# Will this change to a Trainium2 kernel pass its check?

The kernel runs 3 model parts in a row (ast, sdxl, stablelm) on the 8 cores of one Trainium2 chip. It is written with Tile and Bass and kept as a source tree under src/, which a build step joins into one file. The check builds it, runs it in the instruction-level simulator with the race detector on, and compares the outputs with a reference. The source before the change passes.

## The change

~~~diff
--- a/src/ast/attention.py
+++ b/src/ast/attention.py
@@ -20,18 +20,19 @@
     with Section(env, f"a{i}_attention") as s:
         banks = Banks(env)
         made, columns = {}, [slice(j * PART, (j + 1) * PART) for j in range(3)]
-        jobs = [Job(weight, columns[j], 2 + 2 * j, lambda token, j=j: made.update({j: token})) for j in range(3)]
+        jobs = [Job(weight, columns[j], bank, lambda token, j=j: made.update({j: token})) for j, bank in enumerate((4, 6, 2))]
         products.run(s, banks, source.group, jobs, products.halves(cfg.COLS))
         env.stream.signal()
-        keys = [qkv.key(s, banks, 2, rows, slot, made[0], cols.col("b_k", i, rows)) for slot, rows in enumerate((LOW, HIGH))]
-        queries = [qkv.query(s, banks, 4, rows, unit, half, made[1], cols.col("b_q", i, rows)) for unit, rows, half in ((0, LOW, 0), (1, LOW, 1), (2, HIGH, None))]
-        banks.release(2, 2, *keys)
-        banks.release(4, 2, *queries)
+        keys = [qkv.key(s, banks, 4, rows, slot, made[0], cols.col("b_k", i, rows)) for slot, rows in enumerate((LOW, HIGH))]
+        queries = [qkv.query(s, banks, 6, rows, unit, half, made[1], cols.col("b_q", i, rows)) for unit, rows, half in ((0, LOW, 0), (1, LOW, 1), (2, HIGH, None))]
+        banks.release(4, 2, *keys)
+        banks.release(6, 2, *queries)
         units = [Unit(u, slot, outs[u], (queries[u],), (keys[slot],), ()) for u, slot in enumerate((0, 0, 1))]
         s.finish_all(made[2], weight, *source.every)
         work = Attention(s, banks, units)
-        work.ahead(0, *range(6))
-        ready = qkv.value(s, banks, 6, PART, slice(0, 2), made[2], env.tile("vt0"), cols.col("b_v", i))
+        work.ahead(0, 0)
+        ready = qkv.value(s, banks, 2, PART, slice(0, 2), made[2], env.tile("vt0"), 7, cols.col("b_v", i))
+        work.ahead(0, 1, 2)
         for unit in units:
             unit.ready_v = ready
         work.run()
--- a/src/common/qkv.py
+++ b/src/common/qkv.py
@@ -17,18 +17,18 @@
     if bias is None:
         return s.do("dve", env.nc.vector.tensor_scalar_mul, out, src, SCALE, needs=(made,))
     return s.do("dve", env.nc.vector.tensor_scalar, out=out, in0=src, scalar1=bias, scalar2=SCALE, op0=ALU.add, op1=ALU.mult, needs=(made,))
-def value(s, banks, bank, rows, slots, made, vt, bias=None):
-    env, blocks = s.env, TOKENS // PART
-    half = blocks // 2
+def value(s, banks, bank, rows, slots, made, vt, spare, bias=None):
+    env, half = s.env, TOKENS // PART // 2
     flat = evacuate(s, wide(vt[:rows, :]), pair(banks, bank, slice(0, rows)), bias, made)
+    banks.release(bank, 2, flat)
+    out = banks.flat(spare)[:, : half * rows].rearrange("p (b n) -> p b n", n=rows)
     tokens = []
     for i in (0, 1):
-        out = banks.flat(bank + i)[:, : half * rows].rearrange("p (b n) -> p b n", n=rows)
         for b in range(half):
             at = (i * half + b) * PART
-            turned = s.matmul(out[:, b, :], vt[:rows, at : at + PART], env.tile("ident")[:rows, :rows], needs=(flat,), mark=b == half - 1)
+            turned = s.matmul(out[:, b, :], vt[:rows, at : at + PART], env.tile("ident")[:rows, :rows], needs=(flat, *banks.needs(spare)), mark=b == half - 1)
         dst = env.tile("v")[:, i * half : (i + 1) * half, slots, :HEAD]
         tokens.append(s.do("act", env.nc.scalar.copy, dst, out.rearrange("p b (n e) -> p b n e", e=HEAD), needs=(turned,)))
-        banks.release(bank + i, 1, tokens[-1])
+        banks.release(spare, 1, tokens[-1])
     return tokens
 
--- a/src/common/units.py
+++ b/src/common/units.py
@@ -10,7 +10,6 @@
         for b in (
             Buffer(f"weights{i}", [PART, BLOCKS, UNIT], BF16, first, last),
             Buffer(f"rinv{i}", [HEAD, UNIT], F32, first, last),
-            Buffer(f"peaks{i}", [PART, CUTS, 2], F32, first, last),
             Buffer(f"neg{i}", [PART, 8], BF16, first, last),
         )
     ]
@@ -23,26 +22,25 @@
         self.row, self.weighed, self.summed, self.mixed = {}, {}, {}, {}
     def work(self, name, i):
         return self.env.tile(f"{name}{i % BUFS}")
-    def score(self, i, t):
-        s, u, half, bank = self.s, self.units[i], TOKENS // 2, t % 2
-        (b, h), out = divmod(t, 2), self.banks.flat(bank)[:, :half]
-        q, k = self.env.tile("q")[:, u.unit, b * PART : (b + 1) * PART], self.env.tile("k")[:, u.slot, h * half : (h + 1) * half]
-        made = s.matmul(out, q, k, needs=(*u.ready_q, *u.ready_k, *self.banks.needs(bank)), mark=True)
-        self.peak = s.do("dve", self.env.nc.vector.tensor_reduce, out=self.work("peaks", i)[:, b, h : h + 1], in_=out, axis=AXIS.X, op=ALU.max, needs=(made,))
-        self.banks.release(bank, 1, self.peak)
-    def combine(self, i):
-        out, peaks = self.work("neg", i)[:, :CUTS], self.work("peaks", i)[:]
-        self.least = self.s.do("dve", self.env.nc.vector.tensor_reduce, out=out, in_=peaks, axis=AXIS.X, op=ALU.max, negate=True, needs=(self.peak,))
+    def score(self, i, b):
+        s, u, half, bank = self.s, self.units[i], TOKENS // 2, (CUTS * i + b) % 2 * 2
+        q, k, out = self.env.tile("q")[:, u.unit, b * PART : (b + 1) * PART], self.env.tile("k")[:, u.slot, :], self.banks.view(bank, 2)[:, :, :half]
+        needs = (*u.ready_q, *u.ready_k, *self.banks.needs(bank, 2))
+        for h in (0, 1):
+            made = s.matmul(out[:, h, :], q, k[:, h * half : (h + 1) * half], needs=needs, mark=h == 1)
+        least = self.work("neg", i)[:, b : b + 1]
+        self.least = s.do("dve", self.env.nc.vector.tensor_reduce, out=least, in_=out, axis=AXIS.XY, op=ALU.max, negate=True, needs=(made,))
+        self.banks.release(bank, 2, self.least)
     def turn(self, i):
         s, env, bank = self.s, self.env, 6 + i % 2
         neg, row = self.work("neg", i), self.banks.flat(bank)[:1, :UNIT]
         needs = (self.least, *self.banks.needs(bank))
         for b in range(CUTS):
             turned = s.matmul(row[:, b * PART : (b + 1) * PART], neg[:, b : b + 1], env.tile("ident")[:], needs=needs, mark=b == CUTS - 1)
-        self.row[i] = s.do("act", env.nc.scalar.copy, env.tile("q")[HEAD : HEAD + 1, self.units[i].unit, :], row, needs=(turned,))
+        self.row[i] = s.do("dve", env.nc.vector.tensor_copy, env.tile("q")[HEAD : HEAD + 1, self.units[i].unit, :], row, needs=(turned,))
         self.banks.release(bank, 1, self.row[i])
     def weigh(self, i, j):
-        s, u, bank = self.s, self.units[i], 2 + j % 2 * 2
+        s, u, bank = self.s, self.units[i], 4
         out, k = self.banks.view(bank, 2)[:, :, :UNIT], self.env.tile("k")[:, u.slot, :]
         for n in (0, 1):
             at = (2 * j + n) * PART
@@ -56,10 +54,12 @@
         pairs = [(v[:, b, u.slot, :], weights[:, b, :]) for b in (2 * j, 2 * j + 1)]
         needs = (self.weighed[i, j], *u.ready_v, *(self.banks.needs(bank) if j == 0 else ()))
         self.summed[i] = s.accumulate(out, pairs, needs, j == 0, 2 * j + 2 == BLOCKS, 2 * j + 2 == BLOCKS)
+    def log(self, i):
+        sums, needs = self.banks.flat(6 + i % 2)[HEAD:, :UNIT], (self.summed[i], self.mixed.get(i - BUFS))
+        self.logs = self.s.do("act", self.env.nc.scalar.activation, self.work("rinv", i)[:], sums, ACT.Ln, needs=needs)
     def invert(self, i):
-        s, rinv, sums = self.s, self.work("rinv", i), self.banks.flat(6 + i % 2)
-        log = s.do("act", self.env.nc.scalar.activation, rinv[:], sums[HEAD:, :UNIT], ACT.Ln, needs=(self.summed[i], self.mixed.get(i - BUFS)))
-        self.inverse = s.do("act", self.env.nc.scalar.activation, rinv[:], rinv[:], ACT.Exp, scale=-1.0, needs=(log,))
+        rinv = self.work("rinv", i)[:]
+        self.inverse = self.s.do("act", self.env.nc.scalar.activation, rinv, rinv, ACT.Exp, scale=-1.0, needs=(self.logs,))
     def divide(self, i):
         s, by_core, bank = self.s, "p (s t) -> p s t", 6 + i % 2
         sums, inverse = (ap.rearrange(by_core, t=HALF) for ap in (self.banks.flat(bank)[:HEAD, :UNIT], self.work("rinv", i)[:]))
@@ -69,32 +69,32 @@
         s.finish(out, self.mixed[i])
     def ahead(self, i, *blocks):
         if i < len(self.units):
-            for t in blocks:
-                self.score(i, t)
+            for b in blocks:
+                self.score(i, b)
     def run(self):
         n = len(self.units)
-        self.follow(0)
+        self.turn(0)
+        self.ahead(1, 0)
         for i in range(n):
             self.weigh(i, 0)
+            if i:
+                self.sum(i - 1, 2)
+                self.log(i - 1)
+            self.ahead(i + 1, 1)
             self.weigh(i, 1)
-            self.ahead(i + 1, 2)
+            self.sum(i, 0)
             if i:
                 self.invert(i - 1)
+            self.ahead(i + 1, 2)
+            self.weigh(i, 2)
+            if i + 1 < n:
+                self.turn(i + 1)
+            if i:
                 self.divide(i - 1)
-            self.sum(i, 0)
-            self.ahead(i + 1, 3)
-            self.weigh(i, 2)
             self.sum(i, 1)
-            self.ahead(i + 1, 4)
-            self.sum(i, 2)
-            self.ahead(i + 1, 5)
-            if i + 1 < n:
-                self.follow(i + 1)
+            self.ahead(i + 2, 0)
+        self.sum(n - 1, 2)
+        self.log(n - 1)
         self.invert(n - 1)
         self.divide(n - 1)
-    def follow(self, i):
-        self.combine(i)
-        self.ahead(i + 1, 0)
-        self.turn(i)
-        self.ahead(i + 1, 1)
 
--- a/src/sdxl/attention.py
+++ b/src/sdxl/attention.py
@@ -23,21 +23,21 @@
         made = {}
         def job(j, bank, rows=PART):
             return Job(weight, slice(j * PART, j * PART + rows), bank, lambda token: made.update({j: token}))
-        products.run(s, banks, source.group, [job(0, 2), job(1, 4), job(2, 6)], products.halves(cfg.COLS))
+        products.run(s, banks, source.group, [job(0, 4), job(1, 6), job(2, 2)], products.halves(cfg.COLS))
         env.stream.signal()
-        keys = [qkv.key(s, banks, bank, rows, slot, made[j]) for slot, (j, bank, rows) in enumerate(((0, 2, LOW), (0, 2, HIGH), (2, 6, LOW)))]
-        places = ((1, 4, LOW, 0), (1, 4, LOW, 1), (1, 4, HIGH, 0), (1, 4, HIGH, 1), (2, 6, HIGH, None))
+        keys = [qkv.key(s, banks, bank, rows, slot, made[j]) for slot, (j, bank, rows) in enumerate(((0, 4, LOW), (0, 4, HIGH), (2, 2, LOW)))]
+        places = ((1, 6, LOW, 0), (1, 6, LOW, 1), (1, 6, HIGH, 0), (1, 6, HIGH, 1), (2, 2, HIGH, None))
         queries = [qkv.query(s, banks, bank, rows, unit, half, made[j]) for unit, (j, bank, rows, half) in enumerate(places)]
-        banks.release(2, 2, keys[1])
-        banks.release(4, 2, queries[3])
-        banks.release(6, 2, keys[2], queries[4])
+        banks.release(4, 2, keys[1])
+        banks.release(6, 2, queries[3])
+        banks.release(2, 2, keys[2], queries[4])
         units = [Unit(u, slot, outs[u], (queries[u],), (keys[slot],), ()) for u, slot in enumerate(UNIT_SLOTS)]
         work = Attention(s, banks, units)
-        beside = iter([lambda t=t: work.ahead(0, t, t + 1) for t in (0, 2, 4)])
-        products.run(s, banks, source.group, [job(3, 2), job(4, 4, HEAD)], [range(cfg.COLS)], beside=beside)
-        s.finish_all(made[4], weight, *source.every)
-        ready = qkv.value(s, banks, 2, PART, slice(0, 2), made[3], env.tile("vt0"))
-        ready += qkv.value(s, banks, 4, HEAD, slice(2, 3), made[4], env.tile("vt1"))
+        beside = iter([lambda b=b: work.ahead(0, b) for b in range(3)])
+        products.run(s, banks, source.group, [job(4, 6, HEAD), job(3, 4)], [range(cfg.COLS)], beside=beside)
+        s.finish_all(made[3], weight, *source.every)
+        ready = qkv.value(s, banks, 6, HEAD, slice(2, 3), made[4], env.tile("vt1"), 7)
+        ready += qkv.value(s, banks, 4, PART, slice(0, 2), made[3], env.tile("vt0"), 7)
         for unit in units:
             unit.ready_v = ready
         work.run()
~~~

## Review

The diff rewrites the class Attention in src/common/units.py: scores now take bank pairs 0-1 and 2-3, weigh moves to bank 4 and the peaks buffer goes. This look asks which lines around the hunks decide the bank of each matmul and the needs of each engine step before the change.

~~~text
$ cat -n src/common/units.py | sed -n '1,80p'
1	from src.common.arena import Buffer
2	from src.common.heads import HALF, UNIT
3	from src.common.shapes import ACT, ALU, AXIS, BF16, F32, HEAD, PART, TOKENS
4	BUFS = 2
5	BLOCKS, CUTS = TOKENS // PART, UNIT // PART
6	def buffers(first, last):
7	    return [
8	        b
9	        for i in range(BUFS)
10	        for b in (
11	            Buffer(f"weights{i}", [PART, BLOCKS, UNIT], BF16, first, last),
12	            Buffer(f"rinv{i}", [HEAD, UNIT], F32, first, last),
13	            Buffer(f"peaks{i}", [PART, CUTS, 2], F32, first, last),
14	            Buffer(f"neg{i}", [PART, 8], BF16, first, last),
15	        )
16	    ]
17	class Unit:
18	    def __init__(self, unit, slot, out, ready_q, ready_k, ready_v):
19	        self.unit, self.slot, self.out, self.ready_q, self.ready_k, self.ready_v = unit, slot, out, ready_q, ready_k, ready_v
20	class Attention:
21	    def __init__(self, s, banks, units):
22	        self.s, self.env, self.banks, self.units = s, s.env, banks, units
23	        self.row, self.weighed, self.summed, self.mixed = {}, {}, {}, {}
24	    def work(self, name, i):
25	        return self.env.tile(f"{name}{i % BUFS}")
26	    def score(self, i, t):
27	        s, u, half, bank = self.s, self.units[i], TOKENS // 2, t % 2
28	        (b, h), out = divmod(t, 2), self.banks.flat(bank)[:, :half]
29	        q, k = self.env.tile("q")[:, u.unit, b * PART : (b + 1) * PART], self.env.tile("k")[:, u.slot, h * half : (h + 1) * half]
30	        made = s.matmul(out, q, k, needs=(*u.ready_q, *u.ready_k, *self.banks.needs(bank)), mark=True)
31	        self.peak = s.do("dve", self.env.nc.vector.tensor_reduce, out=self.work("peaks", i)[:, b, h : h + 1], in_=out, axis=AXIS.X, op=ALU.max, needs=(made,))
32	        self.banks.release(bank, 1, self.peak)
33	    def combine(self, i):
34	        out, peaks = self.work("neg", i)[:, :CUTS], self.work("peaks", i)[:]
35	        self.least = self.s.do("dve", self.env.nc.vector.tensor_reduce, out=out, in_=peaks, axis=AXIS.X, op=ALU.max, negate=True, needs=(self.peak,))
36	    def turn(self, i):
37	        s, env, bank = self.s, self.env, 6 + i % 2
38	        neg, row = self.work("neg", i), self.banks.flat(bank)[:1, :UNIT]
39	        needs = (self.least, *self.banks.needs(bank))
40	        for b in range(CUTS):
41	            turned = s.matmul(row[:, b * PART : (b + 1) * PART], neg[:, b : b + 1], env.tile("ident")[:], needs=needs, mark=b == CUTS - 1)
42	        self.row[i] = s.do("act", env.nc.scalar.copy, env.tile("q")[HEAD : HEAD + 1, self.units[i].unit, :], row, needs=(turned,))
43	        self.banks.release(bank, 1, self.row[i])
44	    def weigh(self, i, j):
45	        s, u, bank = self.s, self.units[i], 2 + j % 2 * 2
46	        out, k = self.banks.view(bank, 2)[:, :, :UNIT], self.env.tile("k")[:, u.slot, :]
47	        for n in (0, 1):
48	            at = (2 * j + n) * PART
49	            made = s.matmul(out[:, n, :], k[:, at : at + PART], self.env.tile("q")[:, u.unit, :], needs=(self.row[i], *self.banks.needs(bank, 2)), mark=n == 1)
50	        token = s.do("act", self.env.nc.scalar.activation, self.work("weights", i)[:, 2 * j : 2 * j + 2, :], out, ACT.Exp, needs=(made, self.summed.get(i - BUFS)))
51	        self.weighed[i, j] = token
52	        self.banks.release(bank, 2, token)
53	    def sum(self, i, j):
54	        s, u, bank = self.s, self.units[i], 6 + i % 2
55	        out, v, weights = self.banks.flat(bank)[:, :UNIT], self.env.tile("v"), self.work("weights", i)
56	        pairs = [(v[:, b, u.slot, :], weights[:, b, :]) for b in (2 * j, 2 * j + 1)]
57	        needs = (self.weighed[i, j], *u.ready_v, *(self.banks.needs(bank) if j == 0 else ()))
58	        self.summed[i] = s.accumulate(out, pairs, needs, j == 0, 2 * j + 2 == BLOCKS, 2 * j + 2 == BLOCKS)
59	    def invert(self, i):
60	        s, rinv, sums = self.s, self.work("rinv", i), self.banks.flat(6 + i % 2)
61	        log = s.do("act", self.env.nc.scalar.activation, rinv[:], sums[HEAD:, :UNIT], ACT.Ln, needs=(self.summed[i], self.mixed.get(i - BUFS)))
62	        self.inverse = s.do("act", self.env.nc.scalar.activation, rinv[:], rinv[:], ACT.Exp, scale=-1.0, needs=(log,))
63	    def divide(self, i):
64	        s, by_core, bank = self.s, "p (s t) -> p s t", 6 + i % 2
65	        sums, inverse = (ap.rearrange(by_core, t=HALF) for ap in (self.banks.flat(bank)[:HEAD, :UNIT], self.work("rinv", i)[:]))
66	        out = self.units[i].out
67	        self.mixed[i] = s.do("dve", self.env.nc.vector.tensor_tensor, out=out[:], in0=sums, in1=inverse, op=ALU.mult, needs=(self.inverse,))
68	        self.banks.release(bank, 1, self.mixed[i], self.inverse)
69	        s.finish(out, self.mixed[i])
70	    def ahead(self, i, *blocks):
71	        if i < len(self.units):
72	            for t in blocks:
73	                self.score(i, t)
74	    def run(self):
75	        n = len(self.units)
76	        self.follow(0)
77	        for i in range(n):
78	            self.weigh(i, 0)
79	            self.weigh(i, 1)
80	            self.ahead(i + 1, 2)
~~~

Lines 36-43 and 63-68 answer it: turn and divide of unit i take bank 6 + i % 2, and turn waits on banks.needs. The diff puts turn(i + 1) before divide(i - 1), on one bank. Other candidates: score pairs, the spare bank, and self.least. This look asks whether the lines from 80 on ran divide before that turn.

~~~text
$ cat -n src/common/units.py | sed -n '74,110p'
74	    def run(self):
75	        n = len(self.units)
76	        self.follow(0)
77	        for i in range(n):
78	            self.weigh(i, 0)
79	            self.weigh(i, 1)
80	            self.ahead(i + 1, 2)
81	            if i:
82	                self.invert(i - 1)
83	                self.divide(i - 1)
84	            self.sum(i, 0)
85	            self.ahead(i + 1, 3)
86	            self.weigh(i, 2)
87	            self.sum(i, 1)
88	            self.ahead(i + 1, 4)
89	            self.sum(i, 2)
90	            self.ahead(i + 1, 5)
91	            if i + 1 < n:
92	                self.follow(i + 1)
93	        self.invert(n - 1)
94	        self.divide(n - 1)
95	    def follow(self, i):
96	        self.combine(i)
97	        self.ahead(i + 1, 0)
98	        self.turn(i)
99	        self.ahead(i + 1, 1)
~~~

The lines of units.py read before left open what banks.needs and banks.release keep for a bank. This look follows those two names from the diff and asks where the class Banks and its methods are defined, and which other callers of Banks stand in src.

~~~text
$ grep -rnE 'class Banks|def (needs|release|flat|view|pair|wide|evacuate)|Banks\(' src
src/sdxl/mlp.py:20:        banks = Banks(env)
src/sdxl/attention.py:22:        banks = Banks(env)
src/common/products.py:25:def pair(banks, bank, rows):
src/common/products.py:27:def wide(ap):
src/common/banks.py:4:class Banks:
src/common/banks.py:8:    def view(self, bank, count=1):
src/common/banks.py:13:    def flat(self, bank):
src/common/banks.py:15:    def needs(self, bank, count=1):
src/common/banks.py:17:    def release(self, bank, count, *tokens):
src/common/softmax.py:28:def wide_scores(env, rows, lhs, rhs, pieces, size):
src/common/qkv.py:8:def evacuate(s, out, src, bias, *needs):
src/ast/mlp.py:20:        banks = Banks(env)
src/ast/attention.py:21:        banks = Banks(env)
src/build.py:175:    def needs(a, b, seen):  # whether loading a needs b loaded first
src/stablelm/attention.py:23:        banks = Banks(env)
src/stablelm/attention.py:37:        banks = Banks(env)
~~~

Lines 81-83 and 91-92 answer it: invert and divide of i - 1 came before follow(i + 1) with its turn. The grep puts class Banks at src/common/banks.py:4, with needs at 15 and release at 17. This look asks whether needs knows a reader that is issued later.

~~~text
$ cat -n src/common/banks.py | sed -n '1,30p'
1	from src.common.shapes import F32, PART
2	TILES = ((0, 2), (2, 2), (4, 2), (6, 2))
3	COLUMNS = 512
4	class Banks:
5	    def __init__(self, env):
6	        self.tiles = [(first, count, env.arena.banks(first, [PART, count, COLUMNS], F32)) for first, count in TILES]
7	        self.free = [()] * 8
8	    def view(self, bank, count=1):
9	        for first, n, tile in self.tiles:
10	            if first <= bank and bank + count <= first + n:
11	                return tile[:, bank - first : bank - first + count, :]
12	        raise AssertionError((bank, count))
13	    def flat(self, bank):
14	        return self.view(bank)[:, 0, :]
15	    def needs(self, bank, count=1):
16	        return [token for i in range(bank, bank + count) for token in self.free[i]]
17	    def release(self, bank, count, *tokens):
18	        for i in range(bank, bank + count):
19	            self.free[i] = tokens
~~~

Lines 15-19 answer it: needs returns the tokens of the latest release, so a divide issued later is unknown to turn. The calls s.do, s.matmul and s.finish run on the object s, which src/ast/attention.py makes with Section. Does src/common/section.py, beside banks.py, show how needs become waits and in which order?

~~~text
$ cat -n src/common/section.py | sed -n '1,80p'
1	ENGINES = ("pe", "act", "dve", "pool")
2	class Token:
3	    def __init__(self, engine, value):
4	        self.engine, self.value = engine, value
5	class Semaphores:
6	    def __init__(self, env, sets=2):
7	        self.sets = [{e: env.tc.alloc_semaphore(f"section{i}_{e}") for e in ENGINES} for i in range(sets)]
8	        self.turn = 0
9	    def take(self):
10	        self.turn += 1
11	        return self.sets[self.turn % len(self.sets)]
12	class Section:
13	    def __init__(self, env, name):
14	        self.env, self.name, self.sems = env, name, env.semaphores.take()
15	        nc = env.nc
16	        self.queues = {"pe": nc.tensor, "act": nc.scalar, "dve": nc.vector, "pool": nc.gpsimd}
17	        self.count, self.seen, self.early = dict.fromkeys(ENGINES, 0), {}, {}
18	        self.used = {e: {} for e in ENGINES}
19	        self.unmarked = False
20	    def __enter__(self):
21	        self.done = {}
22	        self.body = self.env.tc.tile_critical(name=self.name, done=self.done)
23	        self.body.__enter__()
24	        return self
25	    def __exit__(self, *error):
26	        assert error[0] or not self.unmarked, f"{self.name}: the last matmul does not count"
27	        for engine in ENGINES:
28	            tiles = [t for name, t in self.used[engine].items() if name not in self.early]
29	            if self.count[engine]:
30	                self.done.setdefault((self.sems[engine], self.count[engine]), []).extend(t[:] for t in tiles)
31	        for tile, tokens in self.early.values():
32	            for token in tokens:
33	                self.done.setdefault((self.sems[token.engine], token.value), []).append(tile[:])
34	        return self.body.__exit__(*error)
35	    def finish(self, tile, *tokens):
36	        self.early[tile[:].tensor.name] = (tile, tokens)
37	    def finish_all(self, token, *tiles):
38	        for tile in tiles:
39	            self.finish(tile, token)
40	    def need(self, engine, *tokens):
41	        for token in tokens:
42	            if token is not None and self.seen.get((engine, token.engine), 0) < token.value:
43	                self.queues[engine].wait_ge(self.sems[token.engine], token.value)
44	                self.seen[engine, token.engine] = token.value
45	    def touch(self, engine, aps):
46	        for ap in aps:
47	            name = getattr(getattr(ap, "tensor", None), "name", None)
48	            if name in self.env.arena.by_tensor:
49	                self.used[engine][name] = self.env.arena.by_tensor[name]
50	    def mark(self, engine, instruction):
51	        instruction.then_inc(self.sems[engine], 1)
52	        self.count[engine] += 1
53	        return Token(engine, self.count[engine])
54	    def do(self, engine, call, *args, needs=(), **kwargs):
55	        if engine == "pool" and self.count[engine]:
56	            needs = (*needs, Token(engine, self.count[engine]))
57	        self.need(engine, *needs)
58	        self.touch(engine, (*args, *kwargs.values()))
59	        return self.mark(engine, call(*args, **kwargs))
60	    def matmul(self, out, lhs, rhs, start=True, stop=True, needs=(), mark=False):
61	        self.need("pe", *needs)
62	        self.touch("pe", (out, lhs, rhs))
63	        instruction = self.env.nc.tensor.matmul(out, lhsT=lhs, rhs=rhs, start=start, stop=stop)
64	        self.unmarked = not mark
65	        return self.mark("pe", instruction) if mark else None
66	    def accumulate(self, out, pairs, needs=(), start=True, stop=True, mark=True):
67	        last, token = len(pairs) - 1, None
68	        for i, (lhs, rhs) in enumerate(pairs):
69	            token = self.matmul(out, lhs, rhs, start and i == 0, stop and i == last, needs if i == 0 else (), mark and i == last)
70	        return token
~~~

Section lines 40-44 and 54-65 answer it: waits come from the tokens passed as needs, to which a pool step adds pool's own last token, and Section issues steps in call order. This look goes back to the diff, which adds a parameter to qkv.value and drops peaks, combine and follow: does any caller or reader in src still use the old forms?

~~~text
$ grep -rnE 'qkv\.value|value\(s|peaks|combine|follow\(|Attention\(|invert\(|divide\(|\"neg|vt0|vt1' src
src/sdxl/attention.py:35:        work = Attention(s, banks, units)
src/sdxl/attention.py:39:        ready = qkv.value(s, banks, 2, PART, slice(0, 2), made[3], env.tile("vt0"))
src/sdxl/attention.py:40:        ready += qkv.value(s, banks, 4, HEAD, slice(2, 3), made[4], env.tile("vt1"))
src/common/units.py:13:            Buffer(f"peaks{i}", [PART, CUTS, 2], F32, first, last),
src/common/units.py:14:            Buffer(f"neg{i}", [PART, 8], BF16, first, last),
src/common/units.py:31:        self.peak = s.do("dve", self.env.nc.vector.tensor_reduce, out=self.work("peaks", i)[:, b, h : h + 1], in_=out, axis=AXIS.X, op=ALU.max, needs=(made,))
src/common/units.py:33:    def combine(self, i):
src/common/units.py:34:        out, peaks = self.work("neg", i)[:, :CUTS], self.work("peaks", i)[:]
src/common/units.py:35:        self.least = self.s.do("dve", self.env.nc.vector.tensor_reduce, out=out, in_=peaks, axis=AXIS.X, op=ALU.max, negate=True, needs=(self.peak,))
src/common/units.py:38:        neg, row = self.work("neg", i), self.banks.flat(bank)[:1, :UNIT]
src/common/units.py:59:    def invert(self, i):
src/common/units.py:63:    def divide(self, i):
src/common/units.py:76:        self.follow(0)
src/common/units.py:82:                self.invert(i - 1)
src/common/units.py:83:                self.divide(i - 1)
src/common/units.py:92:                self.follow(i + 1)
src/common/units.py:93:        self.invert(n - 1)
src/common/units.py:94:        self.divide(n - 1)
src/common/units.py:95:    def follow(self, i):
src/common/units.py:96:        self.combine(i)
src/common/qkv.py:20:def value(s, banks, bank, rows, slots, made, vt, bias=None):
src/ast/attention.py:32:        work = Attention(s, banks, units)
src/ast/attention.py:34:        ready = qkv.value(s, banks, 6, PART, slice(0, 2), made[2], env.tile("vt0"), cols.col("b_v", i))
src/stablelm/causal.py:22:        neg = self.work("neg", i)[:size, b : b + 1]
src/stablelm/causal.py:29:            turned = s.matmul(row[:, at : at + size], self.work("neg", i)[:size, b : b + 1], self.ident[:size, :size], needs=needs, mark=b == len(ROWS) - 1)
src/stablelm/causal.py:54:    def divide(self, i):
src/stablelm/causal.py:64:    def follow(self, i):
src/stablelm/causal.py:70:        self.follow(0)
src/stablelm/causal.py:74:                self.divide(i - 1)
src/stablelm/causal.py:78:                self.follow(i + 1)
src/stablelm/causal.py:79:        self.divide(len(self.outs) - 1)
~~~

The grep answers it: qkv.value is called at ast/attention.py:34 and sdxl/attention.py:39-40, all rewritten by the diff, and peaks stays in units.py. This look follows the diff into qkv.py, with the spare bank: what do key, query and evacuate read and return, and is the q row above HEAD set by query before a score?

~~~text
$ cat -n src/common/qkv.py | sed -n '1,34p'
1	from src.common.gathered import GROUP
2	from src.common.heads import HALF, SCALE
3	from src.common.products import pair, wide
4	from src.common.shapes import ACT, ALU, HEAD, PART, SHARD, TOKENS
5	def key(s, banks, bank, rows, slot, made, bias=None):
6	    out = wide(s.env.tile("k")[:HEAD, slot, :])
7	    return evacuate(s, out, pair(banks, bank, rows), bias, made)
8	def evacuate(s, out, src, bias, *needs):
9	    if bias is None:
10	        return s.do("act", s.env.nc.scalar.copy, out, src, needs=needs)
11	    return s.do("act", s.env.nc.scalar.activation, out, src, ACT.Identity, bias=bias, needs=needs)
12	def query(s, banks, bank, rows, unit, half, made, bias=None):
13	    env = s.env
14	    out = env.tile("q")[:HEAD, unit, :].rearrange("p (g r t) -> p g r t", r=GROUP, t=HALF)
15	    src = pair(banks, bank, rows).rearrange("p g (r t) -> p g r t", t=SHARD)
16	    src = env.columns(src, env.odd * HALF, HALF) if half is None else src[..., half * HALF : (half + 1) * HALF]
17	    if bias is None:
18	        return s.do("dve", env.nc.vector.tensor_scalar_mul, out, src, SCALE, needs=(made,))
19	    return s.do("dve", env.nc.vector.tensor_scalar, out=out, in0=src, scalar1=bias, scalar2=SCALE, op0=ALU.add, op1=ALU.mult, needs=(made,))
20	def value(s, banks, bank, rows, slots, made, vt, bias=None):
21	    env, blocks = s.env, TOKENS // PART
22	    half = blocks // 2
23	    flat = evacuate(s, wide(vt[:rows, :]), pair(banks, bank, slice(0, rows)), bias, made)
24	    tokens = []
25	    for i in (0, 1):
26	        out = banks.flat(bank + i)[:, : half * rows].rearrange("p (b n) -> p b n", n=rows)
27	        for b in range(half):
28	            at = (i * half + b) * PART
29	            turned = s.matmul(out[:, b, :], vt[:rows, at : at + PART], env.tile("ident")[:rows, :rows], needs=(flat,), mark=b == half - 1)
30	        dst = env.tile("v")[:, i * half : (i + 1) * half, slots, :HEAD]
31	        tokens.append(s.do("act", env.nc.scalar.copy, dst, out.rearrange("p b (n e) -> p b n e", e=HEAD), needs=(turned,)))
32	        banks.release(bank + i, 1, tokens[-1])
33	    return tokens
~~~

Lines 5-19 of qkv.py answer it partly: query writes q[:HEAD] on DVE and key k[:HEAD] on ACT; who sets the q row HEAD before a score was not shown. This look follows the import in qkv.py and the changed job lists into products.py: does run treat banks 4, 6 and 2 and the beside iterator safely, with a wait on release?

~~~text
$ cat -n src/common/products.py | sed -n '1,60p'
1	import itertools
2	from src.common.gathered import GROUP
3	from src.common.shapes import SHARD
4	PIECE = GROUP * SHARD
5	class Job:
6	    def __init__(self, weight, cols, bank, done):
7	        self.weight, self.cols, self.bank, self.done = weight, cols, bank, done
8	        self.rows = cols.stop - cols.start
9	def run(s, banks, moving, jobs, rounds, ready=lambda k: (), beside=iter(())):
10	    for part in rounds:
11	        last = part is rounds[-1]
12	        for job in jobs:
13	            for i in (0, 1):
14	                out = banks.flat(job.bank + i)[: job.rows, :PIECE]
15	                for k in part:
16	                    begin, end = part is rounds[0] and k == part[0], last and k == part[-1]
17	                    needs = (*ready(k), *(banks.needs(job.bank + i) if begin else ()))
18	                    made = s.matmul(out, job.weight[:, k, job.cols], moving(k, i), begin, end, needs, end and i == 1)
19	                for other in itertools.islice(beside, 1):
20	                    other()
21	            if last:
22	                job.done(made)
23	def halves(depth):
24	    return [range(depth // 2), range(depth // 2, depth)]
25	def pair(banks, bank, rows):
26	    return banks.view(bank, 2)[rows, :, :PIECE]
27	def wide(ap):
28	    return ap.rearrange("p (i n) -> p i n", n=PIECE)
~~~

Lines 12-20 of products.py answer it: the first matmul of a job waits on banks.needs of its bank, and at most one beside call follows each bank pass, while the iterator lasts. This look follows the constants in turn and divide and the tile q from units.py: which values have HEAD, UNIT and TOKENS, and who sets the row HEAD of q and k?

~~~text
$ grep -rnE '^(.*, )?(HEAD|UNIT|TOKENS|PART|HALF|SHARD|GROUP)(, .*)? = |tile\("[qkv]"\)|Buffer\("[qkv]"|memset' src
src/sdxl/memory.py:14:    nc.vector.memset(k[HEAD : HEAD + 1], 1.0)
src/sdxl/memory.py:15:    nc.vector.memset(v[:, :, HEAD:], 1.0)
src/common/units.py:29:        q, k = self.env.tile("q")[:, u.unit, b * PART : (b + 1) * PART], self.env.tile("k")[:, u.slot, h * half : (h + 1) * half]
src/common/units.py:42:        self.row[i] = s.do("act", env.nc.scalar.copy, env.tile("q")[HEAD : HEAD + 1, self.units[i].unit, :], row, needs=(turned,))
src/common/units.py:46:        out, k = self.banks.view(bank, 2)[:, :, :UNIT], self.env.tile("k")[:, u.slot, :]
src/common/units.py:49:            made = s.matmul(out[:, n, :], k[:, at : at + PART], self.env.tile("q")[:, u.unit, :], needs=(self.row[i], *self.banks.needs(bank, 2)), mark=n == 1)
src/common/units.py:55:        out, v, weights = self.banks.flat(bank)[:, :UNIT], self.env.tile("v"), self.work("weights", i)
src/common/consts.py:20:    nc.vector.memset(env.tile("ones")[:], 1.0)
src/common/consts.py:22:        nc.vector.memset(env.tile(name)[:], value)
src/common/gathered.py:3:GROUP = 4
src/common/shapes.py:3:PART = 128
src/common/shapes.py:4:TOKENS = 768
src/common/shapes.py:5:SHARD = TOKENS // CORES
src/common/shapes.py:6:HEAD = 64
src/common/qkv.py:6:    out = wide(s.env.tile("k")[:HEAD, slot, :])
src/common/qkv.py:14:    out = env.tile("q")[:HEAD, unit, :].rearrange("p (g r t) -> p g r t", r=GROUP, t=HALF)
src/common/qkv.py:30:        dst = env.tile("v")[:, i * half : (i + 1) * half, slots, :HEAD]
src/common/heads.py:5:HALF = SHARD // 2
src/common/heads.py:6:UNIT = CORES * HALF
src/common/heads.py:12:        Buffer("q", [PART, UNITS, UNIT], BF16, first, last),
src/common/heads.py:13:        Buffer("k", [PART, SLOTS, TOKENS], BF16, first, last),
src/common/heads.py:14:        Buffer("v", [PART, TOKENS // PART, SLOTS, PART], BF16, first, last),
src/common/heads.py:18:    env.nc.gpsimd.memset(env.tile("k")[HEAD:], 0.0)
src/common/heads.py:19:    env.nc.gpsimd.memset(env.tile("k")[HEAD : HEAD + 1], 1.0)
src/common/heads.py:20:    env.nc.gpsimd.memset(env.tile("v")[:, :, :, HEAD:], 1.0)
src/common/heads.py:21:    env.nc.gpsimd.memset(env.tile("q")[HEAD:], 0.0)
src/common/heads.py:23:    env.nc.vector.memset(env.tile("q")[HEAD : HEAD + 1], 0.0)
src/common/heads.py:41:            env.nc.vector.tensor_copy(env.tile("v")[:parts, part, slots, :HEAD], src)
src/stablelm/config.py:4:TOKENS = 320
src/stablelm/causal.py:20:        q, k = self.env.tile("q")[:, i, at : at + size], self.env.tile("k")[:, i, : at + size]
src/stablelm/causal.py:30:        self.row[i] = s.do("act", self.env.nc.scalar.copy, self.env.tile("q")[HEAD : HEAD + 1, i, :N], row, needs=(turned,))
src/stablelm/causal.py:41:            made.append(self.masked(outs[b], self.env.tile("k")[:, i, at : at + size], self.env.tile("q")[:, i, at:N], 0, 1, needs))
src/stablelm/causal.py:53:            self.summed[i] = s.matmul(self.banks.flat(bank)[:, at:N], self.env.tile("v")[:size, b, i, :], weights[:size, b, at:N], b == 0, last, needs, last)
src/stablelm/project.py:47:            dst = env.tile("v")[:size, part, 2 * j : 2 * j + 2, :HEAD]
~~~

The grep answers it: HEAD is 64, UNIT is CORES * HALF, TOKENS is 768, and heads.py:18-23 sets the rows from HEAD up in q and k with memset. This look follows src/common/heads.py: in which function do lines 18-23 stand?

~~~text
$ cat -n src/common/heads.py | sed -n '1,45p'
1	from concourse import bass
2	from src.common.arena import Buffer
3	from src.common.shapes import BF16, CORES, HEAD, PART, SHARD, TOKENS
4	SLOTS = 4
5	HALF = SHARD // 2
6	UNIT = CORES * HALF
7	UNITS = 5
8	SCALE = 0.125
9	LOW, HIGH = slice(0, HEAD), slice(HEAD, PART)
10	def buffers(first, last):
11	    return [
12	        Buffer("q", [PART, UNITS, UNIT], BF16, first, last),
13	        Buffer("k", [PART, SLOTS, TOKENS], BF16, first, last),
14	        Buffer("v", [PART, TOKENS // PART, SLOTS, PART], BF16, first, last),
15	        *(Buffer(f"vt{i}", [PART, TOKENS], BF16, first, last) for i in (0, 1)),
16	    ]
17	def prepare(env):
18	    env.nc.gpsimd.memset(env.tile("k")[HEAD:], 0.0)
19	    env.nc.gpsimd.memset(env.tile("k")[HEAD : HEAD + 1], 1.0)
20	    env.nc.gpsimd.memset(env.tile("v")[:, :, :, HEAD:], 1.0)
21	    env.nc.gpsimd.memset(env.tile("q")[HEAD:], 0.0)
22	def clear_maxima(env):
23	    env.nc.vector.memset(env.tile("q")[HEAD : HEAD + 1], 0.0)
24	class PairSplit:
25	    def __init__(self, env, whole):
26	        self.env, self.whole = env, whole
27	    def mine(self, view):
28	        at = self.env.odd * (self.whole + HEAD)
29	        return view[..., bass.ds(at, self.whole)]
30	    def middle(self, view):
31	        return view[..., self.whole : self.whole + HEAD]
32	def turn_values(env, vt, slots, cuts):
33	    rows = vt.shape[0]
34	    turned = env.arena.psum("one", [PART, len(cuts), rows], BF16)
35	    for b, (at, size) in enumerate(cuts):
36	        env.nc.tensor.transpose(turned[:size, b, :], vt[:, at : at + size], env.tile("ident")[:rows, :rows])
37	    whole = sum(size == cuts[0][1] for _, size in cuts)
38	    for parts, part in ((cuts[0][1], slice(0, whole)), (cuts[-1][1], slice(whole, len(cuts)))):
39	        if part.start < part.stop:
40	            src = turned[:parts, part, :].rearrange("p b (n e) -> p b n e", e=HEAD)
41	            env.nc.vector.tensor_copy(env.tile("v")[:parts, part, slots, :HEAD], src)
~~~

Lines 17-23 of heads.py answer it in part: lines 18-21 stand in prepare and line 23 in clear_maxima; where these are called was not shown. banks.py:6 takes its tiles from env.arena.banks. This look follows arena.py, imported by units.py: does bank 6 map to one fixed PSUM tensor, so that turn(i + 1) and divide(i - 1) meet in the same bytes?

~~~text
$ grep -rnE 'bank|psum|PSUM' src/common/arena.py
36:        self.psum_pool = stack.enter_context(tc.psum_pool(name="banks", bufs=1))
45:    def banks(self, first, shape, dtype=F32):
46:        return self.known(self.psum_pool.tile(shape, dtype, name=f"bank{first}", offset=first * BANK_BYTES))
47:    def psum(self, group, shape, dtype=F32):
50:        return self.banks(firsts[self.turn[group] % len(firsts)], shape, dtype)
~~~

Lines 45-46 of arena.py answer it: bank 6 is placed at a fixed offset, first * BANK_BYTES, so both steps meet in one bank. The comparison tolerance and the callers of clear_maxima were not shown and stay open. Does the check fail on values, as the order of turn and divide suggests?

## Verdict

1. The change regroups the PSUM banks, moves value to spare bank 7 and, in run, issues turn(i + 1) before divide(i - 1). Both take bank 6 + i % 2 (units.py:37, 64), the same bank at a fixed offset (arena.py:45-46).
2. Before, divide(i - 1) (line 83) preceded follow(i + 1) (line 92), so turn's banks.needs held the divide tokens. Now needs (banks.py:15-19) returns an older release, the row copy of turn(i - 1) for i = 1 and 2 and divide(0) for i = 3, and for pe, act and dve Section adds only given waits (section.py:40-65).
3. For i = 1, turn(2) writes row 0 of bank 6 after sum(0, 2), while log(0) has read rows from 64. Its DVE copy waits for that matmul, and divide(0) follows on DVE. It reads rows 0 to 63, so row 0 holds negated maxima: an ordered overwrite, hence no race.
4. Log against turn: weigh(i, 2) waits for the exp of weigh(i, 1) on bank 4, later on ACT than log(i - 1). Closed.
5. Score pairs and the spare bank wait on banks.needs; value releases its pair after evacuation and the spare after each copy. Each token precedes its wait, so no cycle is seen. self.least is block 2 at each turn. Callers of value all match. Closed.
6. Open: the tolerance and where clear_maxima is called. Feature 0 of one unit in ast and of three in sdxl is replaced, likely beyond tolerance.

Forecast: wrong values.

## The check

~~~text
tile_stack_ast_sdxl_stablelm.py: 44 modules, 1648 lines
Relative error of output 0 in the simulator: 1.047e-01
Relative error of output 1 in the simulator: 1.370e-01
Relative error of output 2 in the simulator: 1.428e-01
E   AssertionError: relative error 1.046907e-01 > 2e-2 in output 0
E   assert 0.10469070137172178 < 0.02
1 failed
~~~

## Finding the cause

The output answers it: wrong values, with relative errors of 1.047e-01, 1.370e-01 and 1.428e-01 against 2e-2. The tolerance is now known. This look follows the run of the changed units.py: at which lines do turn, divide, log and invert stand now?

~~~text
$ grep -rnE 'self\.(turn|divide|log|invert|sum|weigh|ahead)\(|banks\.(needs|release)|def |self\.least|if i' src/common/units.py
6:def buffers(first, last):
17:    def __init__(self, unit, slot, out, ready_q, ready_k, ready_v):
20:    def __init__(self, s, banks, units):
23:    def work(self, name, i):
25:    def score(self, i, b):
28:        needs = (*u.ready_q, *u.ready_k, *self.banks.needs(bank, 2))
32:        self.least = s.do("dve", self.env.nc.vector.tensor_reduce, out=least, in_=out, axis=AXIS.XY, op=ALU.max, negate=True, needs=(made,))
33:        self.banks.release(bank, 2, self.least)
34:    def turn(self, i):
37:        needs = (self.least, *self.banks.needs(bank))
41:        self.banks.release(bank, 1, self.row[i])
42:    def weigh(self, i, j):
47:            made = s.matmul(out[:, n, :], k[:, at : at + PART], self.env.tile("q")[:, u.unit, :], needs=(self.row[i], *self.banks.needs(bank, 2)), mark=n == 1)
50:        self.banks.release(bank, 2, token)
51:    def sum(self, i, j):
55:        needs = (self.weighed[i, j], *u.ready_v, *(self.banks.needs(bank) if j == 0 else ()))
57:    def log(self, i):
60:    def invert(self, i):
63:    def divide(self, i):
68:        self.banks.release(bank, 1, self.mixed[i], self.inverse)
70:    def ahead(self, i, *blocks):
71:        if i < len(self.units):
74:    def run(self):
76:        self.turn(0)
77:        self.ahead(1, 0)
79:            self.weigh(i, 0)
80:            if i:
81:                self.sum(i - 1, 2)
82:                self.log(i - 1)
83:            self.ahead(i + 1, 1)
84:            self.weigh(i, 1)
85:            self.sum(i, 0)
86:            if i:
87:                self.invert(i - 1)
88:            self.ahead(i + 1, 2)
89:            self.weigh(i, 2)
90:            if i + 1 < n:
91:                self.turn(i + 1)
92:            if i:
93:                self.divide(i - 1)
(46 lines in all)
~~~

The earlier lines left open where clear_maxima, defined at heads.py:22, is called. That bears on whether row HEAD of q is zero before the scores of an attention section. This look asks where the calls stand in src.

~~~text
$ grep -rnE 'clear_maxima|heads\.prepare|prepare\(' src
src/main.py:38:        heads.prepare(env)
src/sdxl/attention.py:50:    heads.clear_maxima(env)
src/common/heads.py:17:def prepare(env):
src/common/heads.py:22:def clear_maxima(env):
src/ast/attention.py:44:    heads.clear_maxima(env)
~~~

The greps answer it: turn stands at units.py:91 ahead of divide at 93, and clear_maxima is called at sdxl/attention.py:50 and ast/attention.py:44. This look reads those lines whole: does anything between 89 and 97 need the old order?

~~~text
$ cat -n src/common/units.py | sed -n '25,100p'
25	    def score(self, i, b):
26	        s, u, half, bank = self.s, self.units[i], TOKENS // 2, (CUTS * i + b) % 2 * 2
27	        q, k, out = self.env.tile("q")[:, u.unit, b * PART : (b + 1) * PART], self.env.tile("k")[:, u.slot, :], self.banks.view(bank, 2)[:, :, :half]
28	        needs = (*u.ready_q, *u.ready_k, *self.banks.needs(bank, 2))
29	        for h in (0, 1):
30	            made = s.matmul(out[:, h, :], q, k[:, h * half : (h + 1) * half], needs=needs, mark=h == 1)
31	        least = self.work("neg", i)[:, b : b + 1]
32	        self.least = s.do("dve", self.env.nc.vector.tensor_reduce, out=least, in_=out, axis=AXIS.XY, op=ALU.max, negate=True, needs=(made,))
33	        self.banks.release(bank, 2, self.least)
34	    def turn(self, i):
35	        s, env, bank = self.s, self.env, 6 + i % 2
36	        neg, row = self.work("neg", i), self.banks.flat(bank)[:1, :UNIT]
37	        needs = (self.least, *self.banks.needs(bank))
38	        for b in range(CUTS):
39	            turned = s.matmul(row[:, b * PART : (b + 1) * PART], neg[:, b : b + 1], env.tile("ident")[:], needs=needs, mark=b == CUTS - 1)
40	        self.row[i] = s.do("dve", env.nc.vector.tensor_copy, env.tile("q")[HEAD : HEAD + 1, self.units[i].unit, :], row, needs=(turned,))
41	        self.banks.release(bank, 1, self.row[i])
42	    def weigh(self, i, j):
43	        s, u, bank = self.s, self.units[i], 4
44	        out, k = self.banks.view(bank, 2)[:, :, :UNIT], self.env.tile("k")[:, u.slot, :]
45	        for n in (0, 1):
46	            at = (2 * j + n) * PART
47	            made = s.matmul(out[:, n, :], k[:, at : at + PART], self.env.tile("q")[:, u.unit, :], needs=(self.row[i], *self.banks.needs(bank, 2)), mark=n == 1)
48	        token = s.do("act", self.env.nc.scalar.activation, self.work("weights", i)[:, 2 * j : 2 * j + 2, :], out, ACT.Exp, needs=(made, self.summed.get(i - BUFS)))
49	        self.weighed[i, j] = token
50	        self.banks.release(bank, 2, token)
51	    def sum(self, i, j):
52	        s, u, bank = self.s, self.units[i], 6 + i % 2
53	        out, v, weights = self.banks.flat(bank)[:, :UNIT], self.env.tile("v"), self.work("weights", i)
54	        pairs = [(v[:, b, u.slot, :], weights[:, b, :]) for b in (2 * j, 2 * j + 1)]
55	        needs = (self.weighed[i, j], *u.ready_v, *(self.banks.needs(bank) if j == 0 else ()))
56	        self.summed[i] = s.accumulate(out, pairs, needs, j == 0, 2 * j + 2 == BLOCKS, 2 * j + 2 == BLOCKS)
57	    def log(self, i):
58	        sums, needs = self.banks.flat(6 + i % 2)[HEAD:, :UNIT], (self.summed[i], self.mixed.get(i - BUFS))
59	        self.logs = self.s.do("act", self.env.nc.scalar.activation, self.work("rinv", i)[:], sums, ACT.Ln, needs=needs)
60	    def invert(self, i):
61	        rinv = self.work("rinv", i)[:]
62	        self.inverse = self.s.do("act", self.env.nc.scalar.activation, rinv, rinv, ACT.Exp, scale=-1.0, needs=(self.logs,))
63	    def divide(self, i):
64	        s, by_core, bank = self.s, "p (s t) -> p s t", 6 + i % 2
65	        sums, inverse = (ap.rearrange(by_core, t=HALF) for ap in (self.banks.flat(bank)[:HEAD, :UNIT], self.work("rinv", i)[:]))
66	        out = self.units[i].out
67	        self.mixed[i] = s.do("dve", self.env.nc.vector.tensor_tensor, out=out[:], in0=sums, in1=inverse, op=ALU.mult, needs=(self.inverse,))
68	        self.banks.release(bank, 1, self.mixed[i], self.inverse)
69	        s.finish(out, self.mixed[i])
70	    def ahead(self, i, *blocks):
71	        if i < len(self.units):
72	            for b in blocks:
73	                self.score(i, b)
74	    def run(self):
75	        n = len(self.units)
76	        self.turn(0)
77	        self.ahead(1, 0)
78	        for i in range(n):
79	            self.weigh(i, 0)
80	            if i:
81	                self.sum(i - 1, 2)
82	                self.log(i - 1)
83	            self.ahead(i + 1, 1)
84	            self.weigh(i, 1)
85	            self.sum(i, 0)
86	            if i:
87	                self.invert(i - 1)
88	            self.ahead(i + 1, 2)
89	            self.weigh(i, 2)
90	            if i + 1 < n:
91	                self.turn(i + 1)
92	            if i:
93	                self.divide(i - 1)
94	            self.sum(i, 1)
95	            self.ahead(i + 2, 0)
96	        self.sum(n - 1, 2)
97	        self.log(n - 1)
98	        self.invert(n - 1)
99	        self.divide(n - 1)
~~~

Lines 89-93 answer it: weigh(i, 2) is followed by turn(i + 1) and then divide(i - 1), and line 94 needs neither order. The patch exchanges the two. Does the relative error fall below 2e-2 once divide is issued first?

The message names a relative error of 1.047e-01 in output 0 against 2e-2. The new run in units.py issues turn(i + 1) at line 91 and divide(i - 1) at line 93, and both use bank 6 + i % 2 (lines 35, 64). When turn asks banks.needs (line 37), the latest release of the bank is the row token of turn(i - 1) for i = 1 and 2, and that of divide(0) for i = 3; divide(i - 1) has not released it yet. Its matmul (line 39) therefore writes row 0 over the finished sums. The DVE copy at line 40 waits for it, and divide follows on the same queue, reading rows 0 to 63 with the negated maxima in row 0. The change moved turn ahead of divide; before, divide released the bank first.

~~~diff
--- a/src/common/units.py
+++ b/src/common/units.py
@@ -87,10 +87,10 @@
                 self.invert(i - 1)
             self.ahead(i + 1, 2)
             self.weigh(i, 2)
+            if i:
+                self.divide(i - 1)
             if i + 1 < n:
                 self.turn(i + 1)
-            if i:
-                self.divide(i - 1)
             self.sum(i, 1)
             self.ahead(i + 2, 0)
         self.sum(n - 1, 2)
~~~

The check likely passes: turn(i + 1) then waits for the tokens of divide(i - 1), which read row 0 first. Divide waits on an Exp issued before it, so no cycle of waits should arise, and the regrouped banks stay as the change set them.

~~~text
tile_stack_ast_sdxl_stablelm.py: 44 modules, 1648 lines
Relative error of output 0 in the simulator: 3.859e-03
Relative error of output 1 in the simulator: 4.687e-03
Relative error of output 2 in the simulator: 4.704e-03
1 passed
~~~

The fix was run again with one part left out at a time (lines of the changed kernel):
- src/common/units.py:90: needed; without it: E   AssertionError: Releasing unallocated Tile BassTileRelease(name='I-3710', opcode='TileRelease', engine=EngineType.SP, debug=OpDebugInfo(op_name=None, tensorizer_id=None, filename='
- src/common/units.py:92: needed; without it: E   concourse.bass_interp.WorkerRaceCondition: Worker process crashed during simulation: 1 (exit code 1), 2 (exit code 1), 3 (exit code 1), 4 (exit code 1), 5 (exit code 1), 6 (exit code 1), 7 (exit c

## Why

In src/common/units.py, turn and divide of unit i both use PSUM bank 6 + i % 2, so units i - 1 and i + 1 share a bank. The change issued turn(i + 1) before divide(i - 1). Banks.needs then gave turn the tokens of an older release, so nothing made turn wait for that divide. Turn's matmuls put negated maxima in row 0 of the finished sums, and divide followed the row copy on DVE. Output 0 failed with relative error 1.047e-01, limit 2e-2. Exchanging only these two calls gave 3.859e-03 and a pass, which isolates their order, though no run printed row 0. Here, turn(i + 1) issued before divide(i - 1) on their shared bank gave wrong values; the source before the change and the passing version issued that divide first.

Read before the verdict: src/common/units.py:1-80, src/common/units.py:74-110, src/common/banks.py:1-30, src/common/section.py:1-80, src/common/qkv.py:1-34, src/common/products.py:1-60, src/common/heads.py:1-45.
